# Will this change to a Trainium2 kernel pass its check?

The kernel runs 4 model parts in a row (falcon, t5enc, olmo, t5dec) on the 8 cores of one Trainium2 chip. It is written with Tile and Bass and kept as a source tree under src/, which a build step joins into one file. The check builds it, runs it in the instruction-level simulator with the race detector on, and compares the outputs with a reference. The source before the change passes.

## The change

~~~diff
--- a/src/olmo/final.py
+++ b/src/olmo/final.py
@@ -27,7 +27,7 @@
     x = s.tile("x_next", [P, D], key="mix_all0")
     s.ex.land(x)
     tokens_to_all(s.ex, "x_next", x[:], src)
-    s.ex.arrive("x_next")
+    s.ex.arrive("x_next", hold=True)
     s.prog.next_x = NextX([x[:]])
 def store_x(s):
     store_rows(s.tc, [(s.prog.outs[2][0:P, :], s.prog.next_x.rows[0])])
--- a/src/olmo/plan.py
+++ b/src/olmo/plan.py
@@ -19,7 +19,7 @@
     tot=6, keys=(0, 4), queries=(1, 7), sc=((2, 3), (6, 0)), pt=((4, 1), (4, 5)), mx=((2, 3), (6, 7)),
     x2=((0, 1, 2, 3), (4, 5, 6, 7)), y=(4, 5), gu=range(8),
     dn=(((0,), (1,), (2,), (3,)), ((5,), (6,), (7, 2), (5, 3))),
-    oss=(6, 0), ft=(7, 6), fo=(5, 1),
+    oss=(0, 0), ft=(1, 6), fo=(4, 1),
 )
 def plan():
     fixed, at = {name: int(at * KB) for name, at in SBUF.items()}, 180 * KB
--- a/src/olmo/stages.py
+++ b/src/olmo/stages.py
@@ -40,7 +40,7 @@
     s.y_own = [s.tile(f"y_own{i}", [P, YW], F32) for i in range(NT)]
     s.part_all0 = s.tile("part_all0", [P, N_CORES, CW])
     s.part_all1 = [s.tile(f"part_all1_{n}", [P, 512], key="part_all1", plus=n * KB) for n in range(4)]
-    s.ex.open(9, [*s.mix_all, *s.y_all, *s.y_own, s.part_all0, *s.part_all1])
+    s.ex.open(14, [*s.mix_all, *s.y_all, *s.y_own, s.part_all0, *s.part_all1])
 def queries_keys_values(s, load):
     start(s)
     s.ssq_all = s.tile("ssq_all", [4 * N_CORES, P], F32)
@@ -157,7 +157,7 @@
     finish_hidden(s, range(14, KD))
     for i in range(NT):
         s.ex.broadcast("part0", s.y_own[i][:], s.ys[i][:], TOKENS, group="parts")
-def down_and_rows(s, fill, load):
+def down_and_rows(s, fill, share, load):
     s.nc.scalar.preload_act_table_set("natural_log_exp_and_others")
     s.late = s.tile("late", [P, 4, CW], F32)
     part = lambda i, n: s.tile(f"part{i}_{n}", [P, 512], key="part", plus=(4 * i + n) * KB)
@@ -176,23 +176,24 @@
     for n in range(2):
         down(s, 1, n)
         send_part(n, "part1")
+    square_rows(s, add_partials(s), 0)
+    own_sums(s, 0)
+    own_rows(s, 0)
     down(s, 1, 2)
     send_part(2, "part1")
     s.ex.arrive("part1")
+    rows0 = s.tile("rows0", [P, CW])
+    norm_and_add(s, 0, rows0[:])
+    rows_to_all(s, rows0[:])
     for c in range(2):
         down(s, 1, 3, c)
         send_part(3, "part13", slice(c * CW, (c + 1) * CW))
     s.ex.arrive("part13")
-    square_rows(s, add_partials(s), 0)
-    own_sums(s, 0)
-    own_rows(s, 0)
-    rows0 = s.tile("rows0", [P, CW])
-    norm_and_add(s, 0, rows0[:])
     own_sums(s, 1)
-    rows_to_all(s, rows0[:])
-    load(s.prog.next_x.rows)
+    own_rows(s, 1)
+    share()
+    load()
     store_x(s)
-    own_rows(s, 1)
     fill("rows")
     s.slots = s.mix_all[1][:].rearrange("p r h t -> p r (h t)")
     s.prog.late_landing = [s.mix_all[1]]
--- a/src/schedule.py
+++ b/src/schedule.py
@@ -18,7 +18,7 @@
     ("olmo", olmo.output_projection, ("t5dec", t5dec.fill), ("t5enc", t5enc.stores)),
     ("t5dec", t5dec.early),
     ("olmo", olmo.hidden),
-    ("olmo", olmo.down_and_rows, ("t5dec", t5dec.fill), ("t5dec", t5dec.early_behind)),
+    ("olmo", olmo.down_and_rows, ("t5dec", t5dec.fill), ("t5dec", t5dec.share), ("t5dec", t5dec.early_behind)),
     ("t5dec", t5dec.early_rest),
     ("t5dec", t5dec.self_attention, ("olmo", olmo.last_sums), ("olmo", olmo.last_norm), ("olmo", olmo.last_rows)),
     ("t5dec", t5dec.cross),
--- a/src/t5dec/memory.py
+++ b/src/t5dec/memory.py
@@ -13,7 +13,9 @@
     for part, ps in enumerate(banks):
         split_copy(st.nc, memT[:, block(part, 8), :], ps, 5)
 def share_tiles(st, tiles):
-    moves = [(f"mem{n}", st.t[f"memT{n}"][:], st.t[f"memT{OWN_TILES + n}"][:]) for n in tiles]
+    theirs = [st.tile(f"memT{OWN_TILES + n}", [P, KD, P]) for n in tiles]
+    st.ex.land(*theirs)
+    moves = [(f"mem{n}", st.t[f"memT{n}"][:], there[:]) for n, there in zip(tiles, theirs)]
     st.ex.send(to_sibling(moves), "shared", forget=True)
     for n in tiles:
         st.ex.arrive(f"mem{n}")
--- a/src/t5dec/plan.py
+++ b/src/t5dec/plan.py
@@ -4,8 +4,8 @@
 from src.t5dec.config import FL, RT
 SBUF = {
     **{f"mem{n}": (76, 80, 84, 112)[n] for n in range(4)}, "wck": 8, "kT": 52, "v": 96, "squares": 100,
-    **{f"memT{n}": (164, 168, 172, 176, 148, 152, 156, 160)[n] for n in range(RT)},
-    "wq": 64, "wk": 72, "wv": 80, "wcq": 88, "wcv": 104, "wo": 112, "wco": 120,
+    **{f"memT{n}": (164, 168, 172, 176, 104, 108, 112, 116)[n] for n in range(RT)},
+    "wq": 64, "wk": 72, "wv": 80, "wcq": 88, "wco": 120, "wcv": 148, "wo": 156,
     "g_a_row": 16, "g_c_row": 180, "g_m_row": 180.5,
     "wg0": 0, "wu0": 20, "wg1": 25, "wu1": 132, "wg2": 64, "wu2": 69, "wg3": 74, "wu3": 79,
     **{f"wd{n}": at for n, at in enumerate((8, 10.5, 13, 5, 104, 106.5, 109, 15.5))},
@@ -35,8 +35,7 @@
 def first_loads(st):
     return row(st, "g_a", D) + square(st, "wq") + square(st, "wk") + square(st, "wv")
 def next_loads(st):
-    gains = row(st, "g_c", CW) + row(st, "g_m", CW)
-    return square(st, "wcv") + gains + square(st, "wo") + square(st, "wcq")
+    return square(st, "wcv") + row(st, "g_c", CW) + row(st, "g_m", CW) + square(st, "wo")
 def ffn(st, n):
     slots = lambda src: by_rows(st.ins[src])[:, 4 * n : 4 * n + 4, :]
     return [st.filled(f"{name}{n}", [P, 4, FL], slots(src)) for name, src in (("wg", "w_gate"), ("wu", "w_up"))]
--- a/src/t5dec/project.py
+++ b/src/t5dec/project.py
@@ -21,7 +21,7 @@
             out=u[:, m, :], in0=ps[m][:], scalar=gain[:, m : m + 1], in1=resg[:, m, :], op0=ALU.mult, op1=ALU.add
         )
         send(m, u)
-        nc.vector.tensor_tensor(out=xT[:, m, :], in0=ps[m][:], in1=res[:, m, :], op=ALU.add)
+        st.projected = nc.vector.tensor_tensor(out=xT[:, m, :], in0=ps[m][:], in1=res[:, m, :], op=ALU.add)
         nc.scalar.activation(out=sq[:, m, :], in_=xT[:, m, :], func=ACTF.Square)
     return xT, sq
 def square_row(st, name, sq):
--- a/src/t5dec/stages.py
+++ b/src/t5dec/stages.py
@@ -35,8 +35,10 @@
     units(st, UNITS_EARLY[wait], wait if wait in UNIT_BANKS else "tail")
 def early(st):
     st.stream.load(first_loads(st), desc=DESC)
-def early_behind(st, gate):
-    st.stream.load(next_loads(st), gate=gate, desc=DESC)
+def share(st):
+    share_tiles(st, range(OWN_TILES))
+def early_behind(st):
+    st.stream.load(next_loads(st), gate=[st.t[f"memT{n}"][:] for n in range(OWN_TILES, RT)], desc=DESC)
 def early_rest(st):
     st.stream.load(ffn(st, 0), desc=DESC)
 def open_block(st):
@@ -46,9 +48,8 @@
     st.rows1, st.rows2 = (st.tile(name, [N_CORES, T], F32) for name in ("rows1", "rows2"))
     st.hid_all = st.tile("hid_all", [P, KF, T])
     st.outg = st.tile("outg", [P, N_CORES, CW])
-    theirs = [st.tile(f"memT{n}", [P, KD, P]) for n in range(OWN_TILES, RT)]
     st.arriving = [st.mix1_all, st.u1_all, st.rows1, st.mix2_all, st.u2_all, st.rows2, st.hid_all]
-    st.ex.open(23, [*st.arriving, *theirs, st.outg, *st.prog.late_landing])
+    st.ex.open(18, [*st.arriving, st.outg, *st.prog.late_landing])
 def flat(t):
     return t[:].rearrange("p k t -> p (k t)")
 def part(t, n):
@@ -73,8 +74,6 @@
     st.ex.settle_all()
     open_block(st)
     st.ex.exchange("mix1", flat(st.mix1_all), flat(mix1), SPREAD, group="mix1")
-    share_tiles(st, range(OWN_TILES))
-    st.stream.load(square(st, "wco"), gate=[st.mix1_all[:]], desc=DESC)
     norm()
     units(st, UNITS_B)
     send()
@@ -86,11 +85,11 @@
     x0g = gained_residual(st, "x0g", x0, g_c)
     parts = [(slice(0, T), lambda k: st.mix1_all[:, k, :])]
     st.x1, sq1 = project_residual(st, "o", "wo", parts, x0, x0g, g_c, send_u1)
+    st.stream.load(square(st, "wcq") + square(st, "wco"), after=st.projected, desc=DESC)
     units(st, UNITS_C[0])
     st.ex.exchange("q1", st.rows1[:], square_row(st, "o", sq1)[:], ROWS)
     st.x1g = gained_residual(st, "x1g", st.x1, g_m)
     units(st, UNITS_C[1])
-    st.ex.settle("shared")
 def cross(st):
     rest = ffn(st, 1) + ffn(st, 2) + ffn(st, 3) + w_down(st, DOWN_AHEAD)
     st.stream.load(rest, gate=[st.u1_all[:], st.rows1[:]], desc=DESC)
~~~

## Review

The diff moves memT4 to memT7, wcv, wo and the exchange of shared tiles, and adds hold=True to an arrive. This look asks where land, open, arrive, settle, hold and forget are defined and used.

~~~text
$ grep -rnE 'def (land|open|arrive|settle|settle_all|send|exchange|broadcast|gather)\b|hold|forget|\.(land|open|arrive|settle|settle_all)\(' src
src/common/handover.py:41:        ex.forget_owed(sets)
src/common/gated.py:2:    relay, name, done, count, depth, products, activate, multiply, scale=None, between=None, hold_gpsimd=0
src/common/gated.py:23:        if hold_gpsimd:
src/common/gated.py:24:            relay.wait(nc.gpsimd, "pe", hold_gpsimd)
src/common/exchange.py:19:    def open(self, slots, landing, alternate=False):
src/common/exchange.py:33:    def land(self, *tiles):
src/common/exchange.py:48:    def broadcast(self, name, dst, src, pattern, group=None):
src/common/exchange.py:61:    def send(self, plan, group=None, then=None, engines=(ENG.Pool,), forget=False):
src/common/exchange.py:86:                if forget:
src/common/exchange.py:93:    def arrive(self, name, aps=None, hold=False):
src/common/exchange.py:97:            self.slot(name), counts[0], acquire=zones if aps is None else aps, block_collective=hold
src/common/exchange.py:101:    def forget_owed(self, names):
src/common/exchange.py:104:    def exchange(self, name, dst, src, pattern, group=None):
src/common/exchange.py:106:        return self.arrive(name)
src/common/exchange.py:107:    def settle(self, name):
src/common/exchange.py:123:    def settle_all(self):
src/common/exchange.py:125:            self.settle(name)
src/common/exchange.py:126:    def forget(self, name, inst):
src/common/exchange.py:131:    def forget_all(self, inst):
src/common/planner.py:79:                assert (opener, tag) in held, f"planner: {o.name} closes {opener.name}, which holds no bank"
src/common/planner.py:90:    def open(self):
src/common/planner.py:94:        return self.open() if self.tile is None else self.tile
src/common/planner.py:123:    def send(self, name, emit, deps, prio, lag):
src/common/planner.py:125:    def exchange(self, name, plan, group, zones, deps, prio, lag):
src/common/planner.py:128:            self.ex.arrive(name, zones)
src/common/planner.py:130:    def settle(self, name, group, sent, us, prio):
src/common/planner.py:132:        return self.op(name, {"pool": (0.1, self.scoped(name, lambda: self.ex.settle(group)))}, [a], prio)
src/t5dec/stages.py:25:        accumulate(self.nc, out, pairs, then=self.ex.forget_all, **how)
src/t5dec/stages.py:27:        project_T(self.nc, out, weight, x, then=self.ex.forget_all, **how)
src/t5dec/stages.py:51:    st.ex.open(23, [*st.arriving, *theirs, st.outg, *st.prog.late_landing])
src/t5dec/stages.py:73:    st.ex.settle_all()
src/t5dec/stages.py:81:    st.ex.settle("mix1")
src/t5dec/stages.py:93:    st.ex.settle("shared")
src/t5dec/memory.py:17:    st.ex.send(to_sibling(moves), "shared", forget=True)
src/t5dec/memory.py:19:        st.ex.arrive(f"mem{n}")
src/olmo/stages.py:37:    s.ex.settle_all()
src/olmo/stages.py:43:    s.ex.open(9, [*s.mix_all, *s.y_all, *s.y_own, s.part_all0, *s.part_all1])
src/olmo/stages.py:47:    s.ex.land(s.ssq_all)
src/olmo/stages.py:175:    s.ex.arrive("part0")
src/olmo/stages.py:181:    s.ex.arrive("part1")
(75 lines in all)
~~~

The grep showed open, land, send, arrive and settle in src/common/exchange.py, lines 19 to 131. This look asks how slots are counted, what land does to the tile it is given, and what hold and forget change.

~~~text
$ cat -n src/common/exchange.py | sed -n '1,80p'
1	from contextlib import ExitStack
2	import concourse.bass as bass
3	from concourse import mybir
4	from src.common.config import CHIP, ENG, N_CORES
5	from src.common.routes import ARMS, address, mask_of, rank_of
6	BY_SENDER = dict(repeat="R p f -> S p R f")
7	ROWS = dict(repeat="R p f -> S (R p) f")
8	SPREAD = dict(repeat="R (i j) f -> S (R i) (j f)", sizes={"i": 16, "j": 8})
9	TOKENS = dict(rearrange="R (S t) c -> S (t R) c")
10	TOKENS_STACKED = dict(rearrange="R (S t) c -> S (R t) c")
11	TOKENS_BY_SENDER = dict(rearrange="R (S t) c -> S t R c")
12	OWN_SENDS = "own sends"
13	class Group:
14	    def __init__(self, slot):
15	        self.slot, self.due, self.sources = slot, dict.fromkeys(range(N_CORES), 0), {r: [] for r in range(N_CORES)}
16	class Exchange:
17	    def __init__(self, tc):
18	        self.tc, self.cc = tc, None
19	    def open(self, slots, landing, alternate=False):
20	        self.close()
21	        self.landing, self.block = [t[:] for t in landing], ExitStack()
22	        self.cc = self.block.enter_context(
23	            self.tc.collective(
24	                replica_groups=CHIP, sems=slots, shared_outs=self.landing, alternate_barrier_sems=alternate
25	            )
26	        )
27	        self.slots, self.owed, self.groups, self.sent = {}, {}, {}, {}
28	    def close(self):
29	        if self.cc is not None:
30	            assert len(self.slots) == len(self.cc.sems) and not self.owed, (len(self.slots), list(self.owed))
31	            self.block.close()
32	            self.cc = None
33	    def land(self, *tiles):
34	        self.landing.extend(t[:] for t in tiles)
35	    def slot(self, name):
36	        if name not in self.slots:
37	            assert len(self.slots) < len(self.cc.sems), f"{name}: the block has {len(self.slots)} semaphores"
38	            self.slots[name] = self.cc.sems[len(self.slots)]
39	        return self.slots[name]
40	    def _group(self, name):
41	        if name not in self.groups:
42	            self.groups[name] = Group(self.slot(("settled", name)))
43	        return self.groups[name]
44	    def _owe(self, name, rank, count, aps):
45	        counts, zones = self.owed.setdefault(name, (dict.fromkeys(range(N_CORES), 0), []))
46	        counts[rank] += count
47	        zones.extend(ap for ap in aps if not any(ap is one for one in zones))
48	    def broadcast(self, name, dst, src, pattern, group=None):
49	        one = group and self._group(group)
50	        count = self.cc.remote_dma_broadcast_einops(
51	            dst, src, remote_sem=self.slot(name), local_sem=one.slot if one else None, **pattern
52	        )
53	        trigger = self.cc.last_trigger.ins
54	        self.sent.setdefault(name, []).append(trigger)
55	        self.tc.add_to_no_dep_group(OWN_SENDS, trigger)
56	        for rank in range(N_CORES):
57	            self._owe(name, rank, count, [dst])
58	            if one:
59	                one.due[rank] += self.tc.nc.gpsimd.remote_dma_broadcast_local_sem_inc
60	                one.sources[rank].append(src)
61	    def send(self, plan, group=None, then=None, engines=(ENG.Pool,), forget=False):
62	        one, seen = group and self._group(group), set()
63	        steps = {rank: plan(rank) for rank in range(N_CORES)}
64	        for rank, sends in steps.items():
65	            for name, moves in sends:
66	                self.slot(name)
67	                for lanes, _, dsts in moves:
68	                    for to, dst in dsts:
69	                        self._owe(name, to, len(lanes), [dst])
70	        for arm in self.tc.SwitchCoreId(list(engines), n=ARMS):
71	            rank = rank_of(arm)
72	            for name, moves in steps[rank]:
73	                transfers, taken = [], 0
74	                for lanes, src, dsts in moves:
75	                    mask = mask_of(lanes)
76	                    assert not mask & taken, (name, rank, lanes)
77	                    taken |= mask
78	                    to = []
79	                    for core, dst in dsts:
80	                        rid, pnc = address(arm, core, mask)
~~~

The diff edits src/olmo/plan.py in its bank row. This look at the whole file asks where the olmo tiles x_next, rows0, part_all0 and ys lie in SBUF, and which names the bank entries oss, ft and fo carry.

~~~text
$ cat -n src/olmo/plan.py | sed -n '1,70p'
1	from src.common.arena import X_AT, Plan
2	from src.common.config import CW, D, KB, KD, P, block
3	from src.common.stream import Load, by_blocks, one_row
4	from src.olmo.config import E, F, LOAD_DEPTH
5	SBUF = dict(
6	    xT=0,
7	    w_q0=32, w_q1=36, w_k0=40, w_k1=44, w_v0=48, w_v1=52, ang4=56, comb=57,
8	    prob0=32, prob1=33, qh0=35, kh0=35.5, qh1=36, kh1=36.5, wo=56,
9	    x2T=32, hT=40, part=44, yn0=44, yn1=48, late=56,
10	    w_gate=64, w_up=96,
11	    **{f"{name}{i}": 88 + 4 * i + n for i in range(2) for n, name in enumerate(("ca_q", "sa_q", "ca_k", "sa_k"))},
12	    rot_a=120, rot_b=121, qr0=122, qr1=123, kr0=124, kr1=125,
13	    mix_all1=132, part_all0=136,
14	    wd0=0, wd1=140, wd2=148, wd3=156,
15	)
16	LANDING = dict(y_all0=4160, y_all1=4160, y_own0=544, y_own1=544, ssq_all=512, part_all1=4 * KB)
17	BANKS = dict(
18	    xt=(4, 5, 6, 7), q=(0, 2), k=(1, 3), v=(4, 5), ang=3, gb=(1, 2), gm=7, st=6,
19	    tot=6, keys=(0, 4), queries=(1, 7), sc=((2, 3), (6, 0)), pt=((4, 1), (4, 5)), mx=((2, 3), (6, 7)),
20	    x2=((0, 1, 2, 3), (4, 5, 6, 7)), y=(4, 5), gu=range(8),
21	    dn=(((0,), (1,), (2,), (3,)), ((5,), (6,), (7, 2), (5, 3))),
22	    oss=(6, 0), ft=(7, 6), fo=(5, 1),
23	)
24	def plan():
25	    fixed, at = {name: int(at * KB) for name, at in SBUF.items()}, 180 * KB
26	    fixed["mix_all0"] = X_AT["t5dec"]
27	    for name, size in LANDING.items():
28	        fixed[name], at = at, at + size
29	    return Plan(fixed, [(16 * KB, 20 * KB), (at, 204 * KB + 896), (20 * KB, 31 * KB)], BANKS)
30	def first_loads(s):
31	    ins = s.ins
32	    s.grow, s.gm8, s.ang4 = s.tile("grow", [1, 3, CW]), s.tile("gm8", [8, CW]), s.tile("ang4", [64, 2, 4, 64])
33	    loads = [Load(s.grow, one_row(ins[m]), s.grow[:, j, :]) for j, m in enumerate(("g_qn", "g_kn", "g_a2"))]
34	    loads.append(Load(s.gm8, ins["g_m2"].rearrange("(b c) -> b c", b=8)))
35	    angles = lambda m: ins[m].rearrange("(a b) e -> a b e", b=4)
36	    loads += [Load(s.ang4, angles(m), s.ang4[:, j, :, :]) for j, m in enumerate(("cos", "sin"))]
37	    s.w = {}
38	    for m in ("w_q", "w_k", "w_v"):
39	        src = ins[m].rearrange("(h p k) n -> h p k n", p=P, k=8)
40	        for h in range(2):
41	            loads.append(s.filled(f"{m}{h}", [P, 8, CW], src[h]))
42	            s.w |= {(m, 8 * h + k): loads[-1].tile[:, k, :] for k in range(8)}
43	    s.stream.load(loads, depth=LOAD_DEPTH)
44	def wo_load(s):
45	    wo = s.filled("wo", [P, KD, CW], s.ins["w_o"].rearrange("(h e) n -> e h n", e=E))
46	    s.wo = wo.tile
47	    return [wo]
48	def gate_up_loads(s, cuts):
49	    loads = []
50	    views = [s.ins[m].rearrange("(r p i) n -> p r i n", p=P, i=2) for m in ("w_gate", "w_up")]
51	    for lo, hi in zip(cuts, cuts[1:]):
52	        for j, key in enumerate(("w_gate", "w_up")):
53	            name, src = f"w{'gu'[j]}{lo}", views[j][:, lo:hi, :, :]
54	            loads.append(s.filled(name, [P, hi - lo, 2, F], src, key=key, plus=lo * 4 * F))
55	            t = loads[-1].tile
56	            for r in range(lo, hi):
57	                s.wgu[j, r], s.wgu_tile[j, r] = t[:, r - lo, :, :], t
58	    return loads
59	def down_loads(s):
60	    src = by_blocks(s.ins["w_down"])
61	    loads = [s.filled(f"wd{q}", [P, 2, D], src[:, block(q, 2), :]) for q in range(4)]
62	    s.wd = [one.tile for one in loads]
63	    return loads
~~~

The diff moves entries of SBUF in src/t5dec/plan.py. This look at the file asks which other t5dec tiles lie in 104 to 120 KB and 148 to 164 KB, and how large each square weight is.

~~~text
$ cat -n src/t5dec/plan.py | sed -n '1,60p'
1	from src.common.arena import Plan
2	from src.common.config import CW, D, KB, KD, P
3	from src.common.stream import by_rows, one_row
4	from src.t5dec.config import FL, RT
5	SBUF = {
6	    **{f"mem{n}": (76, 80, 84, 112)[n] for n in range(4)}, "wck": 8, "kT": 52, "v": 96, "squares": 100,
7	    **{f"memT{n}": (164, 168, 172, 176, 148, 152, 156, 160)[n] for n in range(RT)},
8	    "wq": 64, "wk": 72, "wv": 80, "wcq": 88, "wcv": 104, "wo": 112, "wco": 120,
9	    "g_a_row": 16, "g_c_row": 180, "g_m_row": 180.5,
10	    "wg0": 0, "wu0": 20, "wg1": 25, "wu1": 132, "wg2": 64, "wu2": 69, "wg3": 74, "wu3": 79,
11	    **{f"wd{n}": at for n, at in enumerate((8, 10.5, 13, 5, 104, 106.5, 109, 15.5))},
12	    "cs_p0": 84, "cs_p1": 86, "cs_p2": 88, "cs_p3": 90, "cs_pT0": 92, "cs_pT1": 94, "cs_pT2": 114, "cs_pT3": 116,
13	    **{f"{name}{n}": 164 + 0.5 * (3 * n + i) for n in range(5) for i, name in enumerate(("gs", "gl", "us"))},
14	}
15	BANKS = dict(
16	    g_a=5, hT=(4, 5), qsT=2, rsb1=5, ksT=3, ss=(2, 3), vs=2, ss_r=4, ss_p=5, ss_m=4,
17	    mem=((0, 1), (7, 4), (0, 1), (7, 4)), xs=5, g_c=5, g_m=4, o=(2, 3), o_row=4,
18	    qc=(2, 3), rs2=4, cs=((4, 6), (2, 4)), cs_p=((1, 6), (1, 2)), cs_m=(7, 3), cs_x=(0, 6), co=(2, 4), co_row=5,
19	    x2n=(0, 1), ff=(2, 4, 5, 6, 7), ff_up=3, rs3=0, rsb3=1, down=(0, 1),
20	)
21	UNIT_BANKS = {"mix": (7, 6), "y": (6,), "tail": (4, 3), "own": (0, 1), "cross": (0,)}
22	COPIED_BY_DVE = ("tail", "cross")
23	def plan():
24	    fixed = {name: int(at * KB) for name, at in SBUF.items()}
25	    small = [(137, 148), (181, 204.875), (31, 52), (56, 64)]
26	    return Plan(fixed, [(int(lo * KB), int(hi * KB)) for lo, hi in small], BANKS)
27	def square(st, name):
28	    return [st.filled(name, [P, KD, CW], by_rows(st.ins[name[0] + "_" + name[1:]]))]
29	def row(st, name, width):
30	    return [st.filled(f"{name}_row", [1, width], one_row(st.ins[name]))]
31	def mem(st, n):
32	    return [st.filled(f"mem{n}", [P, D], st.ins["mem"][P * n : P * n + P, :])]
33	def source_loads(st):
34	    return [one for n in range(4) for one in mem(st, n)]
35	def first_loads(st):
36	    return row(st, "g_a", D) + square(st, "wq") + square(st, "wk") + square(st, "wv")
37	def next_loads(st):
38	    gains = row(st, "g_c", CW) + row(st, "g_m", CW)
39	    return square(st, "wcv") + gains + square(st, "wo") + square(st, "wcq")
40	def ffn(st, n):
41	    slots = lambda src: by_rows(st.ins[src])[:, 4 * n : 4 * n + 4, :]
42	    return [st.filled(f"{name}{n}", [P, 4, FL], slots(src)) for name, src in (("wg", "w_gate"), ("wu", "w_up"))]
43	def w_down(st, parts):
44	    src = by_rows(st.ins["w_down"])
45	    return [st.filled(f"wd{n}", [P, 5, CW], src[:, 5 * n : 5 * n + 5, :]) for n in parts]
~~~

The diff reorders down_and_rows in src/olmo/stages.py. This look asks what stands around it: the tiles opened, the order of matmuls, and the stages that follow.

~~~text
$ cat -n src/olmo/stages.py | sed -n '142,221p'
142	    act, dve = s.nc.scalar.copy, s.nc.vector.tensor_copy
143	    y_norm(s, 0)
144	    for q, evac in enumerate((act, act, dve, dve)):
145	        y_part(s, 0, q, evac)
146	    early, late = range(0, 4), range(4, 8)
147	    gate_up_open(s, early)
148	    gate_up(s, early, range(0, 2), slice(0, P))
149	    y_norm(s, 1)
150	    for q, evac in enumerate((act, act, dve, dve)):
151	        y_part(s, 1, q, evac)
152	    gate_up(s, early, range(0, 2), slice(P, T))
153	    gate_up_open(s, late)
154	    gate_up(s, late, range(0, 2))
155	    gate_up(s, range(0, 8), range(2, 14))
156	    s.nc.scalar.preload_act_table_set("silu_and_others")
157	    finish_hidden(s, range(14, KD))
158	    for i in range(NT):
159	        s.ex.broadcast("part0", s.y_own[i][:], s.ys[i][:], TOKENS, group="parts")
160	def down_and_rows(s, fill, load):
161	    s.nc.scalar.preload_act_table_set("natural_log_exp_and_others")
162	    s.late = s.tile("late", [P, 4, CW], F32)
163	    part = lambda i, n: s.tile(f"part{i}_{n}", [P, 512], key="part", plus=(4 * i + n) * KB)
164	    s.part = [[part(i, n) for n in range(4)] for i in range(NT)]
165	    def send_part(n, name, cols=slice(0, 512)):
166	        s.ex.broadcast(name, s.part_all1[n][:, cols], s.part[1][n][:, cols], TOKENS_STACKED, group="parts")
167	    s.own_ss = {}
168	    down_late_last(s, 0, (0, 1, 2))
169	    for n in range(4):
170	        if n == 3:
171	            down(s, 0, n)
172	        for b in (2 * n, 2 * n + 1):
173	            src = s.part[0][n][:, (b - 2 * n) * CW : (b - 2 * n + 1) * CW]
174	            s.ex.broadcast("part0", s.part_all0[b::8, :, :], src, TOKENS_BY_SENDER, group="parts")
175	    s.ex.arrive("part0")
176	    for n in range(2):
177	        down(s, 1, n)
178	        send_part(n, "part1")
179	    down(s, 1, 2)
180	    send_part(2, "part1")
181	    s.ex.arrive("part1")
182	    for c in range(2):
183	        down(s, 1, 3, c)
184	        send_part(3, "part13", slice(c * CW, (c + 1) * CW))
185	    s.ex.arrive("part13")
186	    square_rows(s, add_partials(s), 0)
187	    own_sums(s, 0)
188	    own_rows(s, 0)
189	    rows0 = s.tile("rows0", [P, CW])
190	    norm_and_add(s, 0, rows0[:])
191	    own_sums(s, 1)
192	    rows_to_all(s, rows0[:])
193	    load(s.prog.next_x.rows)
194	    store_x(s)
195	    own_rows(s, 1)
196	    fill("rows")
197	    s.slots = s.mix_all[1][:].rearrange("p r h t -> p r (h t)")
198	    s.prog.late_landing = [s.mix_all[1]]
199	def last_sums(s):
200	    fo = s.bank("fo", [P, CW], n=1)
201	    for n in range(4):
202	        fold(s, fo, n)
203	    square_rows(s, fo[:], 1)
204	def last_norm(s):
205	    norm_and_add(s, 1, s.slots[:, 0, :])
206	def last_rows(s):
207	    rows_to_rank0(s, s.slots)
~~~

Lines 28 to 46 of exchange.py showed that land extends the landing list and slots must be used up exactly; the olmo plan puts w_up at 96 KB and part at 44 KB, and the diff puts memT4 at 104 KB. This look asks how send, arrive, settle and forget end.

~~~text
$ cat -n src/common/exchange.py | sed -n '80,140p'
80	                        rid, pnc = address(arm, core, mask)
81	                        to.append(bass.Dst(dst, rid=rid, pnc=pnc, write_sem=self.slot(name).sem))
82	                    transfers.append(bass.RemoteDMATransfer(dma_engine_mask=mask, srcs=[src], dsts=to))
83	                    if one and rank not in seen:
84	                        one.sources[rank].append(src)
85	                sent = self.cc.remote_dma_fused(transfers, local_sem=one.slot if one else None)
86	                if forget:
87	                    self.tc.declare_no_dep(sent.ins, group=OWN_SENDS, reason="no bytes in common with them")
88	                if one and rank not in seen:
89	                    one.due[rank] += taken.bit_count()
90	            seen.add(rank)
91	            if then:
92	                then(rank)
93	    def arrive(self, name, aps=None, hold=False):
94	        counts, zones = self.owed.pop(name)
95	        assert len(set(counts.values())) == 1, (name, counts)
96	        return self.cc.wait_inc(
97	            self.slot(name), counts[0], acquire=zones if aps is None else aps, block_collective=hold
98	        )
99	    def arrive_at(self, rank, name, aps):
100	        return self.cc.wait_inc(self.slot(name), self.owed[name][0][rank], acquire=aps)
101	    def forget_owed(self, names):
102	        for name in names:
103	            self.owed.pop(name, None)
104	    def exchange(self, name, dst, src, pattern, group=None):
105	        self.broadcast(name, dst, src, pattern, group)
106	        return self.arrive(name)
107	    def settle(self, name):
108	        group = self.groups[name]
109	        due, group.due = group.due, dict.fromkeys(range(N_CORES), 0)
110	        sources, group.sources = group.sources, {r: [] for r in range(N_CORES)}
111	        if len(set(due.values())) == 1:
112	            every = []
113	            for ap in (ap for r in range(N_CORES) for ap in sources[r]):
114	                if not any(ap is one for one in every):
115	                    every.append(ap)
116	            self._settled(group, due[0], every)
117	        elif any(due.values()):
118	            for arm in self.tc.SwitchCoreId([ENG.Pool], n=ARMS):
119	                self._settled(group, due[rank_of(arm)], sources[rank_of(arm)])
120	    def _settled(self, group, count, sources):
121	        if count:
122	            self.cc.wait_inc(group.slot, count, acquire_for_writing=sources, block_collective=True)
123	    def settle_all(self):
124	        for name in self.groups:
125	            self.settle(name)
126	    def forget(self, name, inst):
127	        for trigger in self.sent[name]:
128	            every = mybir.DependencyQuery.ANY_SYNC
129	            self.tc.declare_no_dep(inst.ins, trigger, query=every, reason="the arrivals cover this core's own block")
130	        return inst
131	    def forget_all(self, inst):
132	        self.tc.declare_no_dep(inst.ins, group=OWN_SENDS, reason="the arrivals cover this core's own block")
133	        return inst
~~~

The printed lines of olmo/stages.py call add_partials, own_sums, own_rows, down and fold, whose definitions were not printed. This look asks where these and the bank users oss, ft, fo and dn are defined.

~~~text
$ grep -rnE 'def (add_partials|square_rows|own_sums|own_rows|norm_and_add|rows_to_all|down|down_late_last|fold|finish_hidden|fill|to_sibling|tokens_to_all|units)\b|"(oss|ft|fo|dn)"|shared_outs|memT|X_AT' src
src/common/handover.py:10:def tokens_to_all(ex, name, x, src, group=None):
src/common/arena.py:6:X_AT = {"t5enc": 32 * KB, "olmo": 140 * KB, "olmo own": 31 * KB, "t5dec": 128 * KB}
src/common/routes.py:40:def to_sibling(moves):
src/common/exchange.py:24:                replica_groups=CHIP, sems=slots, shared_outs=self.landing, alternate_barrier_sems=alternate
src/t5dec/stages.py:32:def fill(st, wait):
src/t5dec/stages.py:49:    theirs = [st.tile(f"memT{n}", [P, KD, P]) for n in range(OWN_TILES, RT)]
src/t5dec/plan.py:7:    **{f"memT{n}": (164, 168, 172, 176, 148, 152, 156, 160)[n] for n in range(RT)},
src/t5dec/memory.py:10:    memT = st.tile(f"memT{n}", [P, KD, P])
src/t5dec/memory.py:14:        split_copy(st.nc, memT[:, block(part, 8), :], ps, 5)
src/t5dec/memory.py:16:    moves = [(f"mem{n}", st.t[f"memT{n}"][:], st.t[f"memT{OWN_TILES + n}"][:]) for n in tiles]
src/t5dec/memory.py:21:    return st.t[f"memT{j}"][:, k, :]
src/t5dec/memory.py:39:def units(st, order, banks="own"):
src/olmo/stages.py:200:    fo = s.bank("fo", [P, CW], n=1)
src/olmo/final.py:6:def add_partials(s):
src/olmo/final.py:7:    ps = s.bank("fo", [P, CW], n=0)
src/olmo/final.py:10:def fold(s, ps, n):
src/olmo/final.py:14:def square_rows(s, y, i):
src/olmo/final.py:18:def norm_and_add(s, i, out):
src/olmo/final.py:20:    total = s.bank("ft", [P, 1], n=i)
src/olmo/final.py:26:def rows_to_all(s, src):
src/olmo/plan.py:1:from src.common.arena import X_AT, Plan
src/olmo/plan.py:26:    fixed["mix_all0"] = X_AT["t5dec"]
src/olmo/ffn.py:18:def finish_hidden(s, ks):
src/olmo/ffn.py:30:def down(s, i, n, part=None):
src/olmo/ffn.py:31:    halves = len(s.plan.banks["dn"][i][n])
src/olmo/ffn.py:34:        ps = s.bank("dn", [P, w], n=(i, n, c))
src/olmo/ffn.py:45:def down_late_last(s, i, ns):
src/olmo/ffn.py:46:    ps = {n: s.bank("dn", [P, 512], n=(i, n, 0)) for n in ns}
src/olmo/oproj.py:42:def own_sums(s, i):
src/olmo/oproj.py:43:    ps = s.own_ss[i] = s.bank("oss", [P, 1], n=i)
src/olmo/oproj.py:45:def own_rows(s, i):
src/falcon/start.py:120:    def fill(pair, e):
src/falcon/plan.py:1:from src.common.arena import X_AT, Plan
src/falcon/plan.py:18:    return Plan({**fixed, "rows": X_AT["t5enc"]}, [(189 * KB, 204 * KB)])
src/t5enc/plan.py:2:from src.common.arena import X_AT, Plan
src/t5enc/plan.py:20:SN = X_AT["olmo"]
src/t5enc/plan.py:28:        fixed |= {f"xy{i}": X_AT["t5enc"] + 4 * KB * i, f"mix{i}": MIX + 4 * KB * i, f"rows{i}": SN + 4 * KB * i}
src/t5enc/plan.py:42:    fixed |= {"g_a": 204 * KB, "own": X_AT["olmo own"]}
src/t5enc/ffn.py:55:def down(e, i, lo, hi):
~~~

exchange.py line 97 passes acquire and block_collective, and line 24 passes shared_outs, to the collective. This look asks where the library handles shared_outs and block_collective, and what releases or guards a landing tile.

~~~text
$ grep -rnE 'shared_outs|block_collective' lib/concourse
(library or docs, not printed)
~~~

The grep gave src/olmo/ffn.py lines 18 to 46 for finish_hidden, down and down_late_last, and lib/concourse/tile.py lines 607 to 806 for the collective rules. This look asks in which order the down parts read wd and banks, and which buffers gate_up and down use.

~~~text
$ cat -n src/olmo/ffn.py | sed -n '1,62p'
1	from src.common.config import ACTF, ALU, F32, KD, P, block
2	from src.common.gated import gated_section
3	from src.common.pe import accumulate
4	from src.olmo.config import FT, T
5	def gate_up_open(s, ms):
6	    for m in ms:
7	        s.gu[m] = s.bank("gu", [P, 2, T], n=m)
8	        s.gu_fresh.add(m)
9	def _gate_up_one(s, m, k, j, cols, start):
10	    pair = (s.wgu[j, k // 2][:, k % 2, block(m)], s.x2T[:, k, cols])
11	    return accumulate(s.nc, s.gu[m][:, j, cols], [pair], start=start, stop=k == KD - 1, skip_group_check=True)
12	def gate_up(s, ms, ks, cols=slice(0, T)):
13	    for k in ks:
14	        for m in ms:
15	            for j in range(2):
16	                _gate_up_one(s, m, k, j, cols, m in s.gu_fresh)
17	                s.gu_fresh.discard(m)
18	def finish_hidden(s, ks):
19	    nc = s.nc
20	    s.hT = [s.tile(f"hT{m}", [P, T], key="hT", plus=512 * m) for m in range(FT)]
21	    sg = [s.tile(f"sg{j}", [P, T], F32) for j in range(2)]
22	    weights = list({id(s.wgu_tile[j, k // 2]): s.wgu_tile[j, k // 2] for k in ks for j in range(2)}.values())
23	    done = {("pe", FT): [*weights, s.x2T], ("act", FT): []}
24	    done |= {("mul", m + 1): [s.hT[m], s.gu[m]] for m in range(FT)}
25	    done["mul", FT] += sg
26	    silu = lambda m: nc.scalar.activation(sg[m % 2][:], s.gu[m][:, 0, :], ACTF.Silu)
27	    multiply = lambda m: nc.vector.tensor_tensor(out=s.hT[m][:], in0=s.gu[m][:, 1, :], in1=sg[m % 2][:], op=ALU.mult)
28	    products = lambda m: [_gate_up_one(s, m, k, j, slice(0, T), False) for k in ks for j in range(2)][-1]
29	    gated_section(s.relay, "hidden", done, FT, 2, products, silu, multiply, hold_gpsimd=1)
30	def down(s, i, n, part=None):
31	    halves = len(s.plan.banks["dn"][i][n])
32	    w = 512 // halves
33	    for c in range(halves) if part is None else (part,):
34	        ps = s.bank("dn", [P, w], n=(i, n, c))
35	        down_sum(s, ps, i, n * 512 + c * w, range(FT))
36	        down_copy(s, ps, i, n, c)
37	def down_sum(s, ps, i, lo, ks):
38	    weight = lambda k: s.wd[k // 2][:, k % 2, lo : lo + ps.shape[1]]
39	    pairs = ((s.hT[k][:, block(i)], weight(k)) for k in ks)
40	    accumulate(s.nc, ps[:], pairs, start=ks[0] == 0, stop=ks[-1] == FT - 1)
41	def down_copy(s, ps, i, n, c=0):
42	    w = ps.shape[1]
43	    copy = s.nc.vector.tensor_copy if (n + c) % 2 and i == 0 else s.nc.scalar.copy
44	    copy(s.part[i][n][:, c * w : (c + 1) * w], ps[:])
45	def down_late_last(s, i, ns):
46	    ps = {n: s.bank("dn", [P, 512], n=(i, n, 0)) for n in ns}
47	    for ks in (range(0, 4), range(4, 6), range(6, FT)):
48	        for n in ns:
49	            down_sum(s, ps[n], i, n * 512, ks)
50	            if ks[-1] == FT - 1:
51	                down_copy(s, ps[n], i, n)
~~~

The grep in lib/ pointed to lib/concourse/tile.py, lines 607 to 806, for shared_outs and block_collective. This look asks what frees a landing zone on the other cores when it is added after the block has opened.

~~~text
$ cat -n lib/concourse/tile.py | sed -n '730,808p'
(library or docs, not printed)
~~~

tile.py lines 747 to 773 showed that a held wait blocks later sends of the collective, so it can stand for a peer's released bytes; ffn.py line 35 reads all hT before a part is done. This look asks where units read memT4 to memT7 and where wcq and the later loads are used.

~~~text
$ cat -n src/t5dec/stages.py | sed -n '13,92p'
13	from src.t5dec.memory import OWN_TILES, share_tiles, units
14	from src.t5dec.plan import UNIT_BANKS, ffn, first_loads, next_loads, plan, source_loads, square, w_down
15	from src.t5dec.project import gained_residual, project_residual, residual_by_token, square_row
16	from src.t5dec.selfatt import (
17	    act_copy, broadcast_tokens, dve_scaled, self_mix, self_probT, self_qk, self_scores, self_softmax, self_v,
18	    token_inv_rms, x_scales, x_squares, x_transposed,
19	)
20	class CrossDecoder(Layer):
21	    def __init__(self, prog):
22	        super().__init__(prog, "t5dec", plan())
23	        self.banks_of = {name: self.banks(order) for name, order in UNIT_BANKS.items()}
24	    def sum(self, out, pairs, **how):
25	        accumulate(self.nc, out, pairs, then=self.ex.forget_all, **how)
26	    def project(self, out, weight, x, **how):
27	        project_T(self.nc, out, weight, x, then=self.ex.forget_all, **how)
28	def early_source(st, gate):
29	    st.stream.load(source_loads(st), gate=gate, desc=DESC)
30	def early_weight(st):
31	    st.stream.load(square(st, "wck"), desc=DESC)
32	def fill(st, wait):
33	    if wait == "mix":
34	        st.tile("kT", [P, 2, S])
35	    units(st, UNITS_EARLY[wait], wait if wait in UNIT_BANKS else "tail")
36	def early(st):
37	    st.stream.load(first_loads(st), desc=DESC)
38	def early_behind(st, gate):
39	    st.stream.load(next_loads(st), gate=gate, desc=DESC)
40	def early_rest(st):
41	    st.stream.load(ffn(st, 0), desc=DESC)
42	def open_block(st):
43	    names = ("mix1_all", "u1_all", "u2_all")
44	    st.mix1_all, st.u1_all, st.u2_all = (st.tile(name, [P, KD, T]) for name in names)
45	    st.mix2_all = st.tile("mix2_all", [P, 2, KD, HALF])
46	    st.rows1, st.rows2 = (st.tile(name, [N_CORES, T], F32) for name in ("rows1", "rows2"))
47	    st.hid_all = st.tile("hid_all", [P, KF, T])
48	    st.outg = st.tile("outg", [P, N_CORES, CW])
49	    theirs = [st.tile(f"memT{n}", [P, KD, P]) for n in range(OWN_TILES, RT)]
50	    st.arriving = [st.mix1_all, st.u1_all, st.rows1, st.mix2_all, st.u2_all, st.rows2, st.hid_all]
51	    st.ex.open(23, [*st.arriving, *theirs, st.outg, *st.prog.late_landing])
52	def flat(t):
53	    return t[:].rearrange("p k t -> p (k t)")
54	def part(t, n):
55	    return flat(t)[:, 1024 * n : 1024 * n + 1024]
56	def self_attention(st, finish, norm, send):
57	    [st.x] = st.prog.next_x.rows
58	    own_columns(st.nc.gpsimd, st.tile("xs", [P, CW])[:], st.x, st.prog.pid(st.nc.gpsimd))
59	    st.tile("v", [P, RT, CW])
60	    ssq = x_squares(st)
61	    x_transposed(st)
62	    self_qk(st, "qsT", "wq", act_copy(st))
63	    x_scales(st, ssq)
64	    self_qk(st, "ksT", "wk", dve_scaled(st))
65	    st.keep_warm(WARM_K, 0)
66	    scores = self_scores(st)
67	    prob, sums = self_softmax(st, scores)
68	    finish()
69	    st.keep_warm(WARM_S, 0)
70	    pT, rq = self_v(st, lambda: self_probT(st, prob, sums))
71	    st.keep_warm(WARM_V, 0)
72	    mix1 = self_mix(st, pT, rq)
73	    st.ex.settle_all()
74	    open_block(st)
75	    st.ex.exchange("mix1", flat(st.mix1_all), flat(mix1), SPREAD, group="mix1")
76	    share_tiles(st, range(OWN_TILES))
77	    st.stream.load(square(st, "wco"), gate=[st.mix1_all[:]], desc=DESC)
78	    norm()
79	    units(st, UNITS_B)
80	    send()
81	    st.ex.settle("mix1")
82	    def send_u1(m, u):
83	        if m == 1:
84	            st.ex.exchange("u1", flat(st.u1_all), flat(u), SPREAD)
85	    x0, g_c, g_m = st.t["xsT"], st.t["g_c"], st.t["g_m"]
86	    x0g = gained_residual(st, "x0g", x0, g_c)
87	    parts = [(slice(0, T), lambda k: st.mix1_all[:, k, :])]
88	    st.x1, sq1 = project_residual(st, "o", "wo", parts, x0, x0g, g_c, send_u1)
89	    units(st, UNITS_C[0])
90	    st.ex.exchange("q1", st.rows1[:], square_row(st, "o", sq1)[:], ROWS)
91	    st.x1g = gained_residual(st, "x1g", st.x1, g_m)
92	    units(st, UNITS_C[1])
~~~

stages.py lines 186 to 195 call square_rows, own_sums, own_rows and norm_and_add; the diff puts the first three, for row 0, ahead of down(s, 1, 2) and norm_and_add ahead of down(s, 1, 3). This look asks which banks, scratch tiles and sends these functions hold, so that the moved banks 0, 1 and 4 can be judged.

~~~text
$ grep -rnE 'own_ss|own_sums|own_rows|square_rows|add_partials|s\.sq|ssq|total|part_all0|s\.bank\(|tokens_to_all|x_next|s\.late|def |in_=|out=' src/olmo/final.py
2:from src.common.handover import NextX, store_rows, to_rank0, tokens_to_all
6:def add_partials(s):
7:    ps = s.bank("fo", [P, CW], n=0)
8:    accumulate(s.nc, ps[:], ((s.const.ident[:], s.part_all0[:, r, :]) for r in range(N_CORES)))
10:def fold(s, ps, n):
14:def square_rows(s, y, i):
17:    s.nc.vector.tensor_tensor(out=s.late[:, 2 + i, :], in0=y, in1=s.gm[:], op=ALU.mult)
18:def norm_and_add(s, i, out):
19:    st, t = s.fs[i], s.late[:, 2 + i, :]
20:    total = s.bank("ft", [P, 1], n=i)
21:    accumulate(s.nc, total[:], [(s.blk[:], st[:, 0:1])])
22:    inv_root_act(s.nc, st[:, 1:2], total[:], 1.0 / D, EPS)
24:        out=out, in0=t, scalar=st[:, 1:2], in1=s.late[:, i, :], op0=ALU.mult, op1=ALU.add
26:def rows_to_all(s, src):
27:    x = s.tile("x_next", [P, D], key="mix_all0")
29:    tokens_to_all(s.ex, "x_next", x[:], src)
30:    s.ex.arrive("x_next")
32:def store_x(s):
34:def rows_to_rank0(s, slots):
35:    def stores(ranks):
~~~

The last lines did not show UNITS_EARLY, so which units fill("rows") runs stays open; they showed banks fo and ft in final.py lines 7 and 20 and that settle_all at t5dec/stages.py line 73 precedes open_block. The question now is whether the check agrees that the held x_next wait guards 104 to 120 KB.

## Verdict

1. The change sends memT0-3 to the sibling inside the olmo block, into memT4-7 at 104-120 KB instead of 148-164, puts wcv and wo at 148-164, and moves own_sums(0) and own_rows(0) ahead of down(1, 2), and norm_and_add and the x_next send ahead of down(1, 3).
2. Weightiest risk: the sibling may still read w_up (from 96 KB, olmo/plan.py:10) when memT4-7 land. Before, the opening of the t5dec block covered the landing. Now x_next arrives with hold, which keeps this collective's later sends behind it (tile.py:747-773). A core's x_next needs its peers' part0, and part0 needs down, which reads all hT (ffn.py:35-40), hence finished gate_up products. Ordered.
3. wd2 and wd3 (148-164) are read by down(1, 3). Only local loads of wcv and wo land there, which likely wait on the local readers; the remote landing has left these bytes.
4. Held wait: part13 sends stand behind it, but x_next is sent ahead of them, and its partial sums read part_all0 (final.py:8), so likely no cycle.
5. Semaphores: four mem slots and one settled slot move, 9+5=14 and 23-5=18; settle_all (stages.py:73) settles shared before open_block.
6. Banks: oss 0, ft 1, fo 4 avoid dn[1] banks 5, 6, 7, 2, 3; dn[0] and gu are finished.
7. Open: UNITS_EARLY, thus whether memT0-3 exist before share, and the readers of memT4-7 against cs_pT2, cs_pT3 and wd4-6; likely ordered locally. On balance it passes.

Forecast: passes.

## The check

~~~text
tile_stack_falcon_t5_olmo_t5dec_b.py: 50 modules, 3269 lines
Relative error of output 0 in the simulator: 4.741e-03
Relative error of output 1 in the simulator: 6.352e-03
Relative error of output 2 in the simulator: 7.200e-03
Relative error of output 3 in the simulator: 8.164e-03
1 passed
~~~

## What the pass rests on

The check passed, so the held x_next wait and the bytes at 104 to 120 KB sufficed, though UNITS_EARLY stayed unread. The diff moved memT4 to memT7 away from wd2 and wd3. This look asks how docs/ describe what the race detector takes as an order between cores.

~~~text
$ grep -rnE '[Rr]ace detect|vector clock|happens-before|RaceCondition' docs
(library or docs, not printed)
~~~

Line 35 of t5dec/stages.py looks up UNITS_EARLY, whose contents were left open in the review. This look asks which units each fill runs and so whether memT0 to memT3 exist before share.

~~~text
$ grep -rnE 'UNITS_|OWN_TILES|UNIT_BANKS|fill\(' src
src/t5dec/stages.py:8:    DESC, DOWN_AHEAD, DOWN_BEHIND, HALF, KF, RT, S, T, UNITS_B, UNITS_C, UNITS_EARLY, WARM_K,
src/t5dec/stages.py:13:from src.t5dec.memory import OWN_TILES, share_tiles, units
src/t5dec/stages.py:14:from src.t5dec.plan import UNIT_BANKS, ffn, first_loads, next_loads, plan, source_loads, square, w_down
src/t5dec/stages.py:23:        self.banks_of = {name: self.banks(order) for name, order in UNIT_BANKS.items()}
src/t5dec/stages.py:32:def fill(st, wait):
src/t5dec/stages.py:35:    units(st, UNITS_EARLY[wait], wait if wait in UNIT_BANKS else "tail")
src/t5dec/stages.py:39:    share_tiles(st, range(OWN_TILES))
src/t5dec/stages.py:41:    st.stream.load(next_loads(st), gate=[st.t[f"memT{n}"][:] for n in range(OWN_TILES, RT)], desc=DESC)
src/t5dec/stages.py:78:    units(st, UNITS_B)
src/t5dec/stages.py:89:    units(st, UNITS_C[0])
src/t5dec/stages.py:92:    units(st, UNITS_C[1])
src/t5dec/cross.py:5:from src.t5dec.config import EPS, HALF, HD, S, UNITS_X, half
src/t5dec/cross.py:85:    units(st, UNITS_X[0], "cross")
src/t5dec/cross.py:92:    units(st, UNITS_X[1], "cross")
src/t5dec/cross.py:95:    units(st, UNITS_X[2], "cross")
src/t5dec/cross.py:99:    units(st, UNITS_X[3], "cross")
src/t5dec/config.py:20:UNITS_EARLY = {
src/t5dec/config.py:23:UNITS_B = "V0 X0 V1 V2 G0 V3"
src/t5dec/config.py:24:UNITS_C = ("K4", "K5 K6 K7 V4 V5")
src/t5dec/config.py:25:UNITS_X = ("v6 w6", "v7 w7", "", "")
src/t5dec/plan.py:21:UNIT_BANKS = {"mix": (7, 6), "y": (6,), "tail": (4, 3), "own": (0, 1), "cross": (0,)}
src/t5dec/memory.py:8:OWN_TILES = RT // 2
src/t5dec/memory.py:16:    theirs = [st.tile(f"memT{OWN_TILES + n}", [P, KD, P]) for n in tiles]
src/olmo/stages.py:85:    fill("statistics")
src/olmo/stages.py:128:    fill("mix")
src/olmo/stages.py:134:    fill("y")
src/olmo/stages.py:197:    fill("rows")
src/falcon/start.py:120:    def fill(pair, e):
src/falcon/start.py:131:    fi = [op(f"fill_qa{p}{e}", {"dve": (0.5, fill(p, e))}, [cc, *k.zeroed], prio=3) for p in range(2) for e in range(2)]
~~~

The held wait stands between x_next and the sends of memT0 to memT3. The earlier grep named lib/concourse/open_sends.py line 656 beside a message on block_collective. This look asks which order that message demands, and whether x_next alone could supply it.

~~~text
$ cat -n lib/concourse/open_sends.py | sed -n '625,675p'
(library or docs, not printed)
~~~

open_sends.py line 656 concerns descriptor ring resets, not landing bytes. stages.py puts part13 behind down(s, 1, 3). An earlier grep put own_sums and own_rows at oproj.py lines 42 and 45. This look asks whether either adds a cross-core wait between x_next and share.

~~~text
$ cat -n src/olmo/oproj.py | sed -n '36,56p'
36	        v.tensor_scalar(out=yn[:, rr, :], in0=y, scalar1=st[:, 1:2], scalar2=None, op0=ALU.mult)
37	def y_part(s, i, q, evac):
38	    ps = s.x2ps[i, q]
39	    blocks = _columns(q, lambda r, h: s.yn[i][:, r, h:CW:2])
40	    turns(s.nc, ((ps[:, j, :], block) for j, block in enumerate(blocks)), s.const.ident[:], start=False)
41	    evac(s.x2T[:, 4 * q : 4 * q + 4, i * P : (i + 1) * P], ps[:])
42	def own_sums(s, i):
43	    ps = s.own_ss[i] = s.bank("oss", [P, 1], n=i)
44	    accumulate(s.nc, ps[:], ((s.blk[:], s.y_own[i][:, c : c + 1]) for c in range(YC, YW)))
45	def own_rows(s, i):
46	    yo = s.y_own[i]
47	    ss = s.tile(f"oss{i}", [P, 1], F32)
48	    inv_root_act(s.nc, ss[:], s.own_ss[i][:], 1.0 / D, EPS)
49	    s.nc.vector.scalar_tensor_tensor(
50	        out=s.late[:, i, :], in0=yo[:, 0:YC].bitcast(BF16), scalar=ss[:], in1=s.xown[:, i, :], op0=ALU.mult, op1=ALU.add
51	    )
~~~

oproj.py lines 42 to 51 compute on y_own, which arrives with part0 (stages.py line 159), so they add no cross-core wait beyond part0. What remains between a core's x_next and its share, besides the part13 arrival without hold, is the held x_next wait. The patch asks whether that wait also covers the peer's reads of wd2 and wd3.

The safety rests on memT4 to memT7 landing at 104 to 120 KB, where w_up was finished before any core could send x_next. With them back at 148 to 164 KB they fall on wd2 and wd3, which the sibling reads in down(s, 1, 3). That stage follows x_next and precedes part13, whose arrival has no hold, so a received x_next does not prove those reads done. The sibling's write should meet the matmul reads of wd2 or wd3 unordered, a data race.

~~~diff
--- a/src/t5dec/plan.py
+++ b/src/t5dec/plan.py
@@ -4,8 +4,8 @@
 from src.t5dec.config import FL, RT
 SBUF = {
     **{f"mem{n}": (76, 80, 84, 112)[n] for n in range(4)}, "wck": 8, "kT": 52, "v": 96, "squares": 100,
-    **{f"memT{n}": (164, 168, 172, 176, 104, 108, 112, 116)[n] for n in range(RT)},
-    "wq": 64, "wk": 72, "wv": 80, "wcq": 88, "wco": 120, "wcv": 148, "wo": 156,
+    **{f"memT{n}": (164, 168, 172, 176, 148, 152, 156, 160)[n] for n in range(RT)},
+    "wq": 64, "wk": 72, "wv": 80, "wcq": 88, "wco": 120, "wcv": 104, "wo": 112,
     "g_a_row": 16, "g_c_row": 180, "g_m_row": 180.5,
     "wg0": 0, "wu0": 20, "wg1": 25, "wu1": 132, "wg2": 64, "wu2": 69, "wg3": 74, "wu3": 79,
     **{f"wd{n}": at for n, at in enumerate((8, 10.5, 13, 5, 104, 106.5, 109, 15.5))},
~~~

Data race: the race detector raises RaceCondition in SBUF between 148 and 164 KB, a remote write of memT4 to memT7 against PE reads of wd2 or wd3 in down_sum, src/olmo/ffn.py lines 37 to 40.

~~~text
tile_stack_falcon_t5_olmo_t5dec_b.py: 50 modules, 3269 lines
E   concourse.bass_interp.WorkerRaceCondition: Worker process crashed during simulation: 1 (exit code 1), 3 (exit code 1), 4 (exit code 1), 5 (exit code 1), 6 (exit code 1), 7 (exit code 1)
E   Worker 1 raised bass_rust.RaceCondition: Multi-core race on memT4_20503: prior op issued by core 0, current op issued by core 1 (detected on core 0)
E   WRITE(memT4_20503) without proper synchronization with prior op READ(wd2_19872) which is core 0 PE instruction #10367, but this WRITE is only synchronized with core 0 PE instructions through #10357.
E   Prior Instruction I-20478 :  PE Matmult out=[dt.float32@dn_b5_20473_set:[[256, 128], [1, 256]]] in=[dt.bfloat16@wd2_19872_set+1536:[[4096, 128], [1, 256]], dt.bfloat16@hT4_20249_set+128:[[256, 128], [1, 128]]] start_tensor_calc=False stop_tensor_calc=False tile_size=(128, 128) tile_position=(0, 0) ldweights=False  layer=timed_kernel/olmo_stages__down_and_rows
E   Current Instruction I-20528 :  PL RemoteDMAHostgenTriggerAnt wait:S[monotonic_255]>=R[Pool_monotonic_255_cnt] out=[dt.bfloat16@memT4_20503_set:[[2048, 128], [1, 2048]]] in=[dt.bfloat16@memT0_19240_set:[[2048, 128], [1, 2048]]] local_sem_update=SyncUpdate(sync_type='semaphore', id=134, ant_name='collective_9_88', update_mode='sem-add-imm', update_value=16, update_reg=None) dma_engine_masks=[65535] alu_ops=[0] n_srcs=[1] n_dsts=[1] dst_core_ids=[4] dst_routing_ids=[0] dst_write_sems=[135] dst_write_sem_names=['collective_10_88'] src_core_ids=[256] src_read_sems=[256] src_read_sem_names=['']  layer=timed_kernel/olmo_stages__down_and_rows
E   Prior READ AP: PhysicalAccessPattern(ap=[[4096, 128], [1, 256]], offset=1536, dtype=dt.bfloat16, dynamic_ap_info=None, memref='wd2_19872', memsetref='wd2_19872_set', shape_register=None, bass_ap=None)
E   Current WRITE AP: PhysicalAccessPattern(ap=[[2048, 128], [1, 2048]], offset=0, dtype=dt.bfloat16, dynamic_ap_info=None, memref='memT4_20503', memsetref='memT4_20503_set', shape_register=None, bass_ap=None)
E   Shadow view of prior READ:1526
E   Shadow view of current WRITE:2805
E   Prior Instruction Traceback:
E     File "test_sim_stack_falcon_t5_olmo_t5dec_b.py", line 1161, in test_tile_stack_falcon_t5_olmo_t5dec_b
E       _rtest()
E     File "test_sim_stack_falcon_t5_olmo_t5dec_b.py", line 867, in test_tile_stack_falcon_t5_olmo_t5dec_b
E       _ret = tile_stack_falcon_t5_olmo_t5dec_b_kernel(tc, ins, outs)
E     File "src/main.py:10, in tile_stack_falcon_t5_olmo_t5dec_b_kernel
E       schedule__run_layers(tc, ins, outs)
E     File "src/schedule.py:32, in schedule__run_layers
E       stage(layers[name], *(schedule__partial(work, layers[guest]) for guest, work in guests))
E     File "src/olmo/stages.py:189, in olmo_stages__down_and_rows
E       olmo_ffn__down(s, 1, 3, c)
E     File "src/olmo/ffn.py:35, in olmo_ffn__down
E       olmo_ffn__down_sum(s, ps, i, n * 512 + c * w, range(olmo_config__FT))
E     File "src/olmo/ffn.py:40, in olmo_ffn__down_sum
E       common_pe__accumulate(s.nc, ps[:], pairs, start=ks[0] == 0, stop=ks[-1] == olmo_config__FT - 1)
E     File "src/common/pe.py:5, in common_pe__accumulate
E       last = nc.tensor.matmul(
E   Current Instruction Traceback:
E     File "test_sim_stack_falcon_t5_olmo_t5dec_b.py", line 1161, in test_tile_stack_falcon_t5_olmo_t5dec_b
E       _rtest()
E     File "test_sim_stack_falcon_t5_olmo_t5dec_b.py", line 867, in test_tile_stack_falcon_t5_olmo_t5dec_b
E       _ret = tile_stack_falcon_t5_olmo_t5dec_b_kernel(tc, ins, outs)
E     File "src/main.py:10, in tile_stack_falcon_t5_olmo_t5dec_b_kernel
E       schedule__run_layers(tc, ins, outs)
E     File "src/schedule.py:32, in schedule__run_layers
E       stage(layers[name], *(schedule__partial(work, layers[guest]) for guest, work in guests))
E     File "src/olmo/stages.py:194, in olmo_stages__down_and_rows
E       share()
E     File "src/t5dec/stages.py:39, in t5dec_stages__share
E       t5dec_memory__share_tiles(st, range(t5dec_memory__OWN_TILES))
E     File "src/t5dec/memory.py:19, in t5dec_memory__share_tiles
...
E       send = self.tc.nc.gpsimd.remote_dma_fused(
E     File "concourse/bass.py", line 778, in checked
E   (The other workers' errors are in this exception's `raised`, and on stderr.)
1 failed
~~~

## Why

In the changed kernel, src/t5dec/plan.py lets memT4 to memT7 land at 104 to 120 KB, outside wd2 (148 KB) and wd3 (156 KB), which down(s, 1, 3) still reads after x_next is sent. That kernel passed. With only the placement taken back (memT4 to memT7 at 148 to 164 KB, wcv and wo at 104 and 112), the held x_next wait stayed, and the run raised a RaceCondition: core 1's write of memT4 against core 0's matmul read of wd2 at src/olmo/ffn.py:40. The runs do not isolate what the hold on x_next contributes, since no run took it away; part0 arrivals may already order the w_up reads.

In these runs, the early send raced when its landing bytes were weights that the sibling's later down part still read, and the kernel passed when they were not.

Read before the verdict: src/common/exchange.py:1-80, src/olmo/plan.py:1-70, src/t5dec/plan.py:1-60, src/olmo/stages.py:142-221, src/common/exchange.py:80-140, src/olmo/ffn.py:1-62, lib/concourse/tile.py:730-808, src/t5dec/stages.py:13-92.
